# Will this change to a Trainium2 kernel pass its check?

The kernel runs 3 model parts in a row (bertl, mixerl, mpt1b) on the 8 cores of one Trainium2 chip. It is written with Tile and Bass and kept as a source tree under src/, which a build step joins into one file. The check builds it, runs it in the instruction-level simulator with the race detector on, and compares the outputs with a reference. The source before the change passes.

## The change

~~~diff
--- a/src/common/output.py
+++ b/src/common/output.py
@@ -1,10 +1,10 @@
 from src.common.ctx import BF
 ROW = {0: 16, 1: 16, 2: 8}
 def buffers(k):
-    return [k.nc.dram_tensor(f"every{i}", list(o.shape), BF, addr_space="Shared") for i, o in enumerate(k.outs)]
-def gather_rows(link, dst, src, i, hold=False, group=None):
-    return link.gather(dst, src, "R (j q) c -> S (j R q) c", hold=hold, group=group, q=ROW[i])
-def store(k, i, rows, cols=slice(None), act=False):
+    return [k.nc.dram_tensor(f"every{i}", list(o.shape), BF, addr_space="Shared") for i, o in enumerate(k.outs[:2])]
+def gather_rows(link, dst, src, i):
+    return link.gather(dst, src, "R (j q) c -> S (j R q) c", q=ROW[i])
+def store(k, out, src, act=False):
     with k.tc.If((k.pid_both if act else k.pid) == 0):
-        (k.nc.scalar if act else k.nc.sync).dma_start(out=k.outs[i][rows, cols], in_=k.every[i][rows, cols])
+        (k.nc.scalar if act else k.nc.sync).dma_start(out=out, in_=src)
 
--- a/src/mixerl/channelnorm.py
+++ b/src/mixerl/channelnorm.py
@@ -19,10 +19,10 @@
         kept = keep(0, marks[0])
         mean, r, _, m = norms.moments(k, ln, 96, EPS, *marks)
         for n in range(2):
-            m = norms.center(k, s.dve, a["n1"][:, c[n]], pair[:96, n, :], mean, r, m, kept)
+            m = norms.center(k, s.dve, a["n1"][:, c[n]], a["x1m"][:, c[n]], mean, r, m, kept)
         s.ends(full[3], a["ot"], a["y0A"], a["ident"])
-        s.ends(kept, a["x1m"], pair)
-        s.ends(m, ln, a["n1"], pair)
+        s.ends(kept, pair)
+        s.ends(m, ln, a["n1"], a["x1m"])
 def flip(k):
     a = k.a
     parts = [(slice(32 * i, 32 * i + 32), a[f"n1T{i}"][:]) for i in range(3)]
--- a/src/mpt1b/plan.py
+++ b/src/mpt1b/plan.py
@@ -16,6 +16,8 @@
     PLAN[f"prp{_i}"] = (100864 + 1024 * _i, (128, 512), BF, 5, 5)
     PLAN[f"ppart{_i}"] = (109056 + 1024 * _i, (128, 512), BF, 5, 5)
 for _i in range(2):
+    PLAN[f"all_y2a{_i}"] = (10240 + 3072 * _i, (128, 1536), BF, 5, 5)
+    PLAN[f"all_y2b{_i}"] = (16384 + 1024 * _i, (128, 512), BF, 5, 5)
     PLAN[f"y2a{_i}"] = (67584 + 3072 * _i, (16, 1536), BF, 5, 5)
     PLAN[f"y2b{_i}"] = (73728 + 1024 * _i, (16, 512), BF, 5, 5)
 
--- a/src/schedule.py
+++ b/src/schedule.py
@@ -53,7 +53,8 @@
 def rows_out(k, link, i, first, last, src):
     output.gather_rows(link, k.every[i][128 * first : 128 * last, :], src, i)
 def store_tile(k, i, j):
-    output.store(k, i, slice(128 * j, 128 * j + 128))
+    tile = slice(128 * j, 128 * j + 128)
+    output.store(k, k.outs[i][tile, :], k.every[i][tile, :])
 def first_link(k):
     a = k.a
     with Link(k, "attention", 5, [a[n][:] for n in ("recvA", "recvB", "allxA0", "allxA1", "allxA2")]) as link:
@@ -76,12 +77,12 @@
     outs = [a[n][:] for n in ("allxB", *(f"rp{j}" for j in range(6)), "ht", "ot")]
     with Link(k, "tokens", 8, [*outs, k.every[0][0:768, :]]) as link:
         mpt1b_loads.up(k)
-        for c, m in [(0, 0), (0, 1), (0, 2), (0, 3), (1, 0)]:
+        for c, m in [(0, 0), (0, 1), (0, 2), (0, 3), (1, 0), (1, 1), (1, 2)]:
             up(k, "wu", f"allxA{c}", f"hidA{c}", m, "bertl")
         outproj.project_b(k)
         early = link.group(4)
         for j in range(6):
-            for c, m in {0: [(1, 1)], 1: [(1, 2)], 2: [(1, 3), (2, 0), (2, 1)], 3: [(2, 2), (2, 3)]}.get(j, []):
+            for c, m in {1: [(1, 3)], 2: [(2, 0), (2, 1)], 3: [(2, 2), (2, 3)]}.get(j, []):
                 up(k, "wu", f"allxA{c}", f"hidA{c}", m, "bertl", drips=1)
             if j == 1:
                 outproj.flip_b(k)
@@ -169,7 +170,7 @@
 def fourth_link(k):
     a = k.a
     copies = iter([*((1, j) for j in range(4)), *((0, j) for j in range(6, 10)), (1, 4), (1, 5)])
-    with Link(k, "mpt", 13, [a[f"prp{i}"][:] for i in range(8)] + [k.every[1][512:768, :], k.every[2][:, :]]) as link:
+    with Link(k, "mpt", 13, [a[f"prp{i}"][:] for i in range(8)] + [k.every[1][512:768, :]] + [a[f"all_y2{p}{g}"][:] for p in "ab" for g in range(2)]) as link:
         for m in range(8):
             mlp.up(k, a[f"pwu{m // 4}"], a["palln"], a["phid"], m, None, 0, wm=m % 4)
             k.stream.drip(m < 4)
@@ -190,7 +191,8 @@
     g, n = mpt1b.PIECES[i]
     mpt1b_finish.finish(k, i)
     if n >= 2:
-        rows, cols = slice(128 * g, 128 * g + 128), slice(0, 1536) if n == 2 else slice(1536, 2048)
-        output.gather_rows(link, k.every[2][rows, cols], k.a[f"y2{'a' if n == 2 else 'b'}{g}"][:], 2)
-        output.store(k, 2, rows, cols, act=(g, n) == (0, 3))
+        part, cols = ("a", slice(0, 1536)) if n == 2 else ("b", slice(1536, 2048))
+        gathered = k.a[f"all_y2{part}{g}"][:]
+        output.gather_rows(link, gathered, k.a[f"y2{part}{g}"][:], 2)
+        output.store(k, k.outs[2][128 * g : 128 * g + 128, cols], gathered, act=(g, n) == (0, 3))
 
~~~

## Review

The diff moves the last output's gathers from the DRAM buffer k.every[2] into four new SBUF tiles all_y2a and all_y2b, changes the channel-norm centre operand, and moves up calls in the tokens link. This look, from the schedule hunks, asks what runs in what order around fourth_link and the finish pieces.

~~~text
$ cat -n src/schedule.py | sed -n '114,193p'
114	        tokenmix.down(k)
115	        link.scatter(a["ot"][:], a["o2"][:], "R (S q) j c -> S (j q) (R c)", hold=True, S=8, q=16)
116	def third_link(k):
117	    a = k.a
118	    outs = ("alln0", "alln1", "alln2", *(f"mrp{j}" for j in range(6)), *(f"rp{j}" for j in range(6, 10)), "palln")
119	    with Link(k, "channels", 10, [*(a[n][:] for n in outs), k.every[0][768:1280, :], k.every[1][0:512, :]]) as link:
120	        for j in (8, 9):
121	            down(k, "wd", "hidB", j - 6, f"part{j}")
122	        channelnorm.norm(k)
123	        k.stream.drip(2)
124	        warm(k, 10, 0)
125	        channelnorm.flip(k)
126	        for c in range(3):
127	            link.gather(a[f"alln{c}"][:], a[f"n1T{c}"][:], "R p k t -> S p R k t")
128	        channelnorm.keep(k)
129	        warm(k, 14, 0)
130	        behind = link.group(4)
131	        for j in range(6, 10):
132	            send_part(k, link, f"rp{j}", f"part{j}", behind)
133	        early = link.group(3)
134	        folds, copies = iter(range(16)), iter(range(6))
135	        def unit(name, n_folds, drips=0):
136	            if isinstance(name, tuple):
137	                up(k, "cwu", f"alln{name[0]}", f"mhid{name[0]}", name[1], "mixerl", drips)
138	            else:
139	                down(k, "cwd", f"mhid{name // 2}", name % 2, f"mpart{name}", drips)
140	                if name < 4:
141	                    send_part(k, link, f"mrp{name}", f"mpart{name}", early if name < 3 else None)
142	            for j in islice(copies, drips):
143	                store_tile(k, 0, j)
144	            for _ in range(n_folds):
145	                fold.fold(k, next(folds))
146	        for c in range(2):
147	            for m in range(4):
148	                unit((c, m), 1, drips=c)
149	        unit((2, 0), 1, drips=1)
150	        for j in range(4):
151	            unit(j, 1, drips=j < 3)
152	        for m in range(1, 4):
153	            unit((2, m), 1)
154	        unit(4, 0, drips=1)
155	        finish.finish(k, 0, lambda made: norm.norm(k, made))
156	        unit(5, 0)
157	        secondnorm.add_kept(k, "B")
158	        norm.flip(k)
159	        link.gather(a["palln"][:], a["pnT"][:], "R p k t -> S p R k t")
160	        last = link.group(2)
161	        for j in (4, 5):
162	            send_part(k, link, f"mrp{j}", f"mpart{j}", last)
163	        rows_out(k, link, 1, 0, 4, a["y1"][0:64])
164	        mpt1b_finish.odd_rows(k)
165	        secondnorm.add_up(k, "B", [6, 7, 8, 9])
166	        secondnorm.second_norm(k, "B")
167	        rows_out(k, link, 0, 6, 10, a["y0B"][:])
168	        warm(k, 4, 0)
169	def fourth_link(k):
170	    a = k.a
171	    copies = iter([*((1, j) for j in range(4)), *((0, j) for j in range(6, 10)), (1, 4), (1, 5)])
172	    with Link(k, "mpt", 13, [a[f"prp{i}"][:] for i in range(8)] + [k.every[1][512:768, :], k.every[2][:, :]]) as link:
173	        for m in range(8):
174	            mlp.up(k, a[f"pwu{m // 4}"], a["palln"], a["phid"], m, None, 0, wm=m % 4)
175	            k.stream.drip(m < 4)
176	            store_tile(k, *next(copies))
177	            if m == 3:
178	                finish.finish(k, 1)
179	                rows_out(k, link, 1, 4, 6, a["y1"][64:96])
180	        for i, (g, n) in enumerate(mpt1b.PIECES):
181	            if i in (1, 2):
182	                store_tile(k, *next(copies))
183	            mlp.down(k, a[f"pwd{n}"], a["phid"], g, a[f"ppart{i}"])
184	            link.scatter(a[f"prp{i}"][:], a[f"ppart{i}"][:], "R (S x) n -> S (R x) n", S=8)
185	            if i >= mpt1b.LAG:
186	                finish_piece(k, link, i - mpt1b.LAG)
187	        for i in range(len(mpt1b.PIECES) - mpt1b.LAG, len(mpt1b.PIECES)):
188	            finish_piece(k, link, i)
189	def finish_piece(k, link, i):
190	    g, n = mpt1b.PIECES[i]
191	    mpt1b_finish.finish(k, i)
192	    if n >= 2:
193	        rows, cols = slice(128 * g, 128 * g + 128), slice(0, 1536) if n == 2 else slice(1536, 2048)
~~~

The lines show fourth_link calling finish_piece, whose gather of the last output stands in the diff, past the end of this listing, while store_tile copies run earlier in the same link. From the plan hunk, this look asks which other tiles of this file take bytes 10240 to 18432.

~~~text
$ cat -n src/mpt1b/plan.py | sed -n '1,50p'
1	from src.common.ctx import BF, F32
2	PLAN = {
3	    "odd": (6144, (16, 2, 1024), BF, 4, 5),
4	    "palln": (127488, (128, 8, 8, 32), BF, 4, 5),
5	    "fold0": (137728, (128, 512), F32, 4, 4),
6	    "fold1": (139776, (128, 512), F32, 4, 4),
7	    "phid": (96768, (128, 8, 2, 128), BF, 5, 5),
8	    "pn": (117248, (96, 1024), BF, 5, 5),
9	    "pnT": (119296, (128, 8, 32), BF, 5, 5),
10	}
11	for _i, _at in enumerate((187904, 196096, 51200, 59392)):
12	    PLAN[f"pwd{_i}"] = (_at, (128, 8, 512), BF, 4, 5)
13	for _i in range(2):
14	    PLAN[f"pwu{_i}"] = (150016 + 16384 * _i, (128, 16, 512), BF, 2, 5)
15	for _i in range(8):
16	    PLAN[f"prp{_i}"] = (100864 + 1024 * _i, (128, 512), BF, 5, 5)
17	    PLAN[f"ppart{_i}"] = (109056 + 1024 * _i, (128, 512), BF, 5, 5)
18	for _i in range(2):
19	    PLAN[f"y2a{_i}"] = (67584 + 3072 * _i, (16, 1536), BF, 5, 5)
20	    PLAN[f"y2b{_i}"] = (73728 + 1024 * _i, (16, 512), BF, 5, 5)
~~~

The Link call takes a list of output tiles and a number, 13 for the mpt link. From the diff's Link and PLAN names, this look asks which files set PLAN entries and where the Link class is defined.

~~~text
$ grep -rnE 'PLAN|class Link|class Stream|def drip|def alloc|Shared' src
src/mpt1b/plan.py:2:PLAN = {
src/mpt1b/plan.py:12:    PLAN[f"pwd{_i}"] = (_at, (128, 8, 512), BF, 4, 5)
src/mpt1b/plan.py:14:    PLAN[f"pwu{_i}"] = (150016 + 16384 * _i, (128, 16, 512), BF, 2, 5)
src/mpt1b/plan.py:16:    PLAN[f"prp{_i}"] = (100864 + 1024 * _i, (128, 512), BF, 5, 5)
src/mpt1b/plan.py:17:    PLAN[f"ppart{_i}"] = (109056 + 1024 * _i, (128, 512), BF, 5, 5)
src/mpt1b/plan.py:19:    PLAN[f"y2a{_i}"] = (67584 + 3072 * _i, (16, 1536), BF, 5, 5)
src/mpt1b/plan.py:20:    PLAN[f"y2b{_i}"] = (73728 + 1024 * _i, (16, 512), BF, 5, 5)
src/bertl/plan.py:2:PLAN = {
src/bertl/plan.py:43:    PLAN["r_" + _n] = (67584 + 2048 * _i, (96, 1024), BF, 0, 4 if _n in ("gm", "bm") else 2)
src/bertl/plan.py:45:    PLAN[f"allxA{_i}"] = (88576 + 4096 * _i, (128, 8, 8, 32), BF, 0, 2)
src/bertl/plan.py:46:    PLAN[f"hidA{_i}"] = (203264 + 2048 * _i, (128, 4, 2, 128), BF, 2, 2)
src/bertl/plan.py:48:    PLAN[f"p{_i}"] = (109056 + 2048 * _i, (128, 2, 512), BF, 1, 1)
src/bertl/plan.py:49:PLAN["ls"] = (117248, (128, 512), F32, 1, 1)
src/bertl/plan.py:50:PLAN["rec"] = (119296, (128, 512), F32, 1, 1)
src/bertl/plan.py:52:    PLAN[f"x{_j}"] = (109056 + 2048 * _j, (128, 1024), BF, 0, 0)
src/bertl/plan.py:54:    PLAN[f"part{_j}"] = (109056 + 2048 * _j, (128, 1024), BF, 2, 3)
src/bertl/plan.py:55:    PLAN[f"rp{_j}"] = (121344 + 2048 * _j, (128, 1024), BF, 1, 3)
src/bertl/plan.py:57:    PLAN[f"part{6 + _j}"] = (43008 + 2048 * _j, (128, 1024), BF, 3, 4)
src/bertl/plan.py:58:    PLAN[f"rp{6 + _j}"] = (100864 + 2048 * _j, (128, 1024), BF, 4, 4)
src/schedule.py:26:    k.a = Arena(tc.nc, plan_of([plan.PLAN, bertl_plan.PLAN, mixerl_plan.PLAN, mpt1b_plan.PLAN]))
src/common/output.py:4:    return [k.nc.dram_tensor(f"every{i}", list(o.shape), BF, addr_space="Shared") for i, o in enumerate(k.outs)]
src/common/stream.py:2:class Stream:
src/common/stream.py:48:    def drip(self, n=1):
src/common/plan.py:2:PLAN = {
src/common/plan.py:14:    PLAN[_n] = (512 + 32 * _i, (128, _w), I32, 0, 0)
src/common/plan.py:15:PLAN["bias"] = (672, (128, 8), BF, 0, 5)
src/common/plan.py:16:PLAN["power"] = (640, (128, 1), F32, 0, 5)
src/common/plan.py:18:    PLAN[f"ln{_i}"] = (3616 + 96 * _i, (128, 24), F32, 0, 5)
src/common/exchange.py:2:class Link:
src/mixerl/plan.py:2:PLAN = {
src/mixerl/plan.py:20:    PLAN[f"n1T{_i}"] = (206848 + 512 * _i, (128, 8, 32), BF, 3, 4)
src/mixerl/plan.py:21:    PLAN[f"alln{_i}"] = (88576 + 4096 * _i, (128, 8, 8, 32), BF, 3, 4)
src/mixerl/plan.py:22:    PLAN[f"mhid{_i}"] = (109056 + 2048 * _i, (128, 4, 2, 128), BF, 4, 4)
src/mixerl/plan.py:24:    PLAN[f"mpart{_j}"] = (115200 + 2048 * _j, (128, 1024), BF, 4, 4)
src/mixerl/plan.py:25:    PLAN[f"mrp{_j}"] = (_at, (128, 1024), BF, 4, 4)
~~~

The grep pointed to four plan files, and src/mpt1b/plan.py places odd at 6144 with 4096 bytes, so it ends at 10240 where all_y2a0 begins. This look asks which entries in all plan files span 10240 to 18432 and the phases they carry, phase 4 and 5 above all.

~~~text
$ grep -rnE '\((BF|F32|[0-9_][0-9 +*_ij]*), \(|_at|for _|": \(' src
src/mpt1b/plan.py:3:    "odd": (6144, (16, 2, 1024), BF, 4, 5),
src/mpt1b/plan.py:4:    "palln": (127488, (128, 8, 8, 32), BF, 4, 5),
src/mpt1b/plan.py:5:    "fold0": (137728, (128, 512), F32, 4, 4),
src/mpt1b/plan.py:6:    "fold1": (139776, (128, 512), F32, 4, 4),
src/mpt1b/plan.py:7:    "phid": (96768, (128, 8, 2, 128), BF, 5, 5),
src/mpt1b/plan.py:8:    "pn": (117248, (96, 1024), BF, 5, 5),
src/mpt1b/plan.py:9:    "pnT": (119296, (128, 8, 32), BF, 5, 5),
src/mpt1b/plan.py:11:for _i, _at in enumerate((187904, 196096, 51200, 59392)):
src/mpt1b/plan.py:12:    PLAN[f"pwd{_i}"] = (_at, (128, 8, 512), BF, 4, 5)
src/mpt1b/plan.py:13:for _i in range(2):
src/mpt1b/plan.py:14:    PLAN[f"pwu{_i}"] = (150016 + 16384 * _i, (128, 16, 512), BF, 2, 5)
src/mpt1b/plan.py:15:for _i in range(8):
src/mpt1b/plan.py:16:    PLAN[f"prp{_i}"] = (100864 + 1024 * _i, (128, 512), BF, 5, 5)
src/mpt1b/plan.py:17:    PLAN[f"ppart{_i}"] = (109056 + 1024 * _i, (128, 512), BF, 5, 5)
src/mpt1b/plan.py:18:for _i in range(2):
src/mpt1b/plan.py:19:    PLAN[f"y2a{_i}"] = (67584 + 3072 * _i, (16, 1536), BF, 5, 5)
src/mpt1b/plan.py:20:    PLAN[f"y2b{_i}"] = (73728 + 1024 * _i, (16, 512), BF, 5, 5)
src/bertl/config.py:3:GROUPS = {"A": (range(6), 96), "B": (range(6, 10), 64)}
src/bertl/config.py:7:ROWS = {"A": ("s", "t", 0, 3), "B": ("s2", "t2", 1, 2)}
src/bertl/probs.py:12:    return 128 * sum(n for _, _, n in CHUNKS[c][0])
src/bertl/probs.py:19:        for _, key, queries, cols in _parts(c, r):
src/bertl/plan.py:3:    "part": (4384, (128, 10, 2, 2), F32, 0, 1),
src/bertl/plan.py:4:    "bv": (4544, (128, 128), BF, 0, 0),
src/bertl/plan.py:5:    "neg": (4800, (128, 10, 2), F32, 0, 0),
src/bertl/plan.py:6:    "wo": (34816, (128, 8, 1024), BF, 0, 2),
src/bertl/plan.py:7:    "hidB": (38912, (128, 4, 4, 128), BF, 3, 3),
src/bertl/plan.py:8:    "wu": (51200, (128, 8, 512), BF, 0, 3),
src/bertl/plan.py:9:    "wd": (59392, (128, 4, 1024), BF, 0, 3),
src/bertl/plan.py:10:    "recvA": (86016, (128, 8, 96), BF, 0, 1),
src/bertl/plan.py:11:    "recvB": (87552, (128, 8, 64), BF, 0, 2),
src/bertl/plan.py:12:    "y0B": (86016, (64, 1024), BF, 4, 5),
src/bertl/plan.py:13:    "allxB": (100864, (128, 8, 8, 64), BF, 0, 3),
src/bertl/plan.py:14:    "xT0": (129536, (128, 8, 640), BF, 0, 0),
src/bertl/plan.py:15:    "xT1": (139776, (128, 8, 640), BF, 0, 0),
src/bertl/plan.py:16:    "s": (133632, (128, 1024), F32, 1, 3),
src/bertl/plan.py:17:    "t": (137728, (128, 1024), F32, 1, 3),
src/bertl/plan.py:18:    "s2": (141824, (128, 1024), F32, 1, 4),
src/bertl/plan.py:19:    "x1TA": (206336, (128, 3, 8, 32), BF, 1, 1),
src/bertl/plan.py:20:    "t2": (145920, (128, 1024), F32, 2, 4),
src/bertl/plan.py:21:    "wq": (150016, (128, 8, 128), BF, 0, 0),
(125 lines in all)
~~~

The grep located class Link at line 2 of src/common/exchange.py. This look, from the number 13 and the added tiles in the diff's Link call, asks how the class counts its gathers, who waits on their arrival, and what the list of outputs is used for.

~~~text
$ cat -n src/common/exchange.py | sed -n '1,75p'
1	from src.common import layout
2	class Link:
3	    def __init__(self, k, name, sends, outs):
4	        self.k, self.name, self.n = k, name, 0
5	        self.guard = k.tc.collective(replica_groups=layout.GROUPS, shared_outs=outs, sems=sends)
6	    def __enter__(self):
7	        self.cc = self.guard.__enter__()
8	        self.k.link = self
9	        return self
10	    def __exit__(self, *exc):
11	        assert exc[0] or self.n == len(self.cc.sems), (self.name, self.n)
12	        return self.guard.__exit__(*exc)
13	    def group(self, n):
14	        self.n += 1
15	        return Group(self.cc.sems[self.n - 1], n)
16	    def _send(self, out, in_, hold, group, **word):
17	        group = group or self.group(1)
18	        inc = self.cc.remote_dma_broadcast_einops(out, in_, remote_sem=group.sem, **word)
19	        if group.add(inc, [out]) and hold is not None:
20	            self.cc.wait_inc(group.sem, group.total, acquire=group.outs, block_collective=hold)
21	        return group
22	    def landed(self, group):
23	        self.cc.wait_inc(group.sem, group.total, acquire=group.outs, block_collective=True)
24	    def scatter(self, out, in_, pattern, hold=False, group=None, **sizes):
25	        return self._send(out, in_, hold, group, rearrange=pattern, sizes=sizes or None)
26	    def gather(self, out, in_, pattern, hold=False, group=None, **sizes):
27	        return self._send(out, in_, hold, group, repeat=pattern, sizes=sizes or None)
28	class Group:
29	    def __init__(self, sem, n):
30	        self.sem, self.left, self.total, self.outs = sem, n, 0, []
31	    def add(self, inc, outs):
32	        self.left -= 1
33	        self.total += inc
34	        self.outs += outs
35	        return self.left == 0
~~~

The grep located class Stream with drip at line 48 of src/common/stream.py. The tokens hunk moves up calls with drips=1 and fourth_link drips too, so this look asks what a drip loads, onto which engine queue, and what it waits for.

~~~text
$ cat -n src/common/stream.py | sed -n '1,62p'
1	HEAD, DRIP = 12, 2
2	class Stream:
3	    def __init__(self, k):
4	        self.k, self.n, self.ring, self.waiting = k, 0, None, []
5	        self.rings = {n: [k.tc.alloc_semaphore(f"load{n}_{i}") for i in range(n)] for n in (HEAD, DRIP)}
6	        self.turns = dict.fromkeys(self.rings, 0)
7	        self.soft = k.tc.alloc_semaphore("load_soft")
8	        self.gate_sem, self.gates = k.tc.alloc_semaphore("gate"), 0
9	        self.use(HEAD)
10	    def use(self, ring):
11	        self.ring = ring
12	    def _next(self, ring, n=1):
13	        at = self.turns[ring]
14	        self.turns[ring] += n
15	        return [(at + i) % ring for i in range(n)]
16	    def load(self, tensor, parts, queue=None):
17	        k = self.k
18	        sem = self.soft if queue is k.nc.gpsimd else self.rings[self.ring][self._next(self.ring)[0]]
19	        self.n += 1
20	        with k.tc.tile_critical(name=f"load{self.n}", done={(sem, 16 * len(parts)): [tensor[:]]}):
21	            for out, src in parts:
22	                (queue or k.nc.sync).dma_start(out=out, in_=src).then_inc(sem, 16)
23	    def indirect(self, tensors, start):
24	        self.n += 1
25	        with self.k.tc.tile_critical(name=f"load{self.n}", done={(self.soft, 16): [t[:] for t in tensors]}):
26	            start().then_inc(self.soft, 16)
27	    def _pieces(self, tensor, src, c0):
28	        kt, m = tensor.shape[1], tensor.shape[2]
29	        rows = src[:, c0 : c0 + m].rearrange("(k p) m -> p k m", p=128)
30	        step = max(1, 1024 // m)
31	        return [(tensor[:, i : i + step, :], rows[:, i : i + step, :]) for i in range(0, kt, step)]
32	    def weight(self, tensor, src, c0=0):
33	        k, ring, pieces = self.k, self.rings[self.ring], self._pieces(tensor, src, c0)
34	        counts, done = [0] * len(ring), {}
35	        self.n += 1
36	        with k.tc.tile_critical(name=f"load{self.n}", done=done):
37	            for r, (out, rows) in zip(self._next(self.ring, len(pieces)), pieces):
38	                if counts[r]:
39	                    k.nc.sync.wait_ge(ring[r], counts[r])
40	                k.nc.sync.dma_start(out=out, in_=rows).then_inc(ring[r], 16)
41	                counts[r] += 16
42	            done.update({(ring[r], c): [tensor[:]] for r, c in enumerate(counts) if c})
43	    def row(self, tensor, src):
44	        self.load(tensor, [(tensor[:], src[:].unsqueeze(0).broadcast_to(list(tensor.shape)))])
45	    def later(self, src, columns, order):
46	        pieces = [iter(self._pieces(tensor, src, c0)) for tensor, c0 in columns]
47	        self.waiting += [(columns[i][0], *next(pieces[i])) for i in order]
48	    def drip(self, n=1):
49	        k = self.k
50	        for tensor, out, src in self.waiting[:n]:
51	            sem = self.rings[DRIP][self._next(DRIP)[0]]
52	            self.n += 1
53	            self.gates += 1
54	            with k.tc.tile_critical(name=f"load{self.n}", done={(sem, 16): [tensor[:]]}):
55	                k.nc.tensor.nop().then_inc(self.gate_sem, 1)
56	                k.nc.sync.wait_ge(self.gate_sem, self.gates)
57	                k.nc.sync.dma_start(out=out, in_=src).then_inc(sem, 16)
58	        del self.waiting[:n]
~~~

Stream.drip takes the next pieces off the waiting list that later fills, and the tokens hunk takes drips=1 away from (1,1) and (1,2), seven drips becoming five there. Exchange shows the listed outs passed as shared_outs; the plan grep was cut at 40 lines, so bytes 10240 to 18432 stay open. This look asks where later is called and where every drip is made.

~~~text
$ grep -rnE 'drip|\.later\(|stream\.use\(' src
src/mpt1b/loads.py:2:    k.stream.later(k.ins["mpt1b_w_up"], [(k.a["pwu0"], 0), (k.a["pwu1"], 512)], [0, 1] * 8)
src/mpt1b/loads.py:4:    k.stream.later(k.ins["mpt1b_w_down"], [(k.a[f"pwd{i}"], 512 * i) for i in range(4)], [2, 2, 3, 0, 1, 2, 3, 0, 1, 2, 3, 0, 1, 0, 1, 3])
src/schedule.py:44:def up(k, w, x, hid, m, layer, drips=0):
src/schedule.py:47:    k.stream.drip(drips)
src/schedule.py:48:def down(k, w, hid, j, part, drips=0):
src/schedule.py:50:    k.stream.drip(drips)
src/schedule.py:85:                up(k, "wu", f"allxA{c}", f"hidA{c}", m, "bertl", drips=1)
src/schedule.py:92:            down(k, "wd", f"hidA{j // 2}", j % 2, f"part{j}", drips=j < 4)
src/schedule.py:105:            up(k, "wu", "allxB", "hidB", m, "bertl", drips=2)
src/schedule.py:108:            down(k, "wd", "hidB", j - 6, f"part{j}", drips=j == 6)
src/schedule.py:113:        k.stream.drip()
src/schedule.py:123:        k.stream.drip(2)
src/schedule.py:135:        def unit(name, n_folds, drips=0):
src/schedule.py:137:                up(k, "cwu", f"alln{name[0]}", f"mhid{name[0]}", name[1], "mixerl", drips)
src/schedule.py:139:                down(k, "cwd", f"mhid{name // 2}", name % 2, f"mpart{name}", drips)
src/schedule.py:142:            for j in islice(copies, drips):
src/schedule.py:148:                unit((c, m), 1, drips=c)
src/schedule.py:149:        unit((2, 0), 1, drips=1)
src/schedule.py:151:            unit(j, 1, drips=j < 3)
src/schedule.py:154:        unit(4, 0, drips=1)
src/schedule.py:175:            k.stream.drip(m < 4)
src/common/stream.py:48:    def drip(self, n=1):
~~~

The grep shows two later calls, src/mpt1b/loads.py lines 2 and 4; pieces of 2 slices make 16 entries from line 2 (two tensors of 16 slices) and 16 from line 4 (four of 8). Drips are in src/schedule.py. This look, from lines 85 to 113 and the tokens hunk, asks how many drips run before the channels link and where the down list joins.

~~~text
$ cat -n src/schedule.py | sed -n '56,115p'
56	    output.store(k, i, slice(128 * j, 128 * j + 128))
57	def first_link(k):
58	    a = k.a
59	    with Link(k, "attention", 5, [a[n][:] for n in ("recvA", "recvB", "allxA0", "allxA1", "allxA2")]) as link:
60	        group_a(k)
61	        k.pid = k.nc.sync.partition_id()
62	        k.pid_both = k.nc.partition_id([EngineType.SP, EngineType.Activation])
63	        link.scatter(a["recvA"][:], a["mixA"][:], "R p S t -> S p R t")
64	        warm(k, 3, 3)
65	        outproj.project_a(k)
66	        group_b(k, lambda k: outproj.flip(k, "A"))
67	        for c in range(3):
68	            link.gather(a[f"allxA{c}"][:], a["x1TA"][:, c], "R p k t -> S p R k t")
69	        link.scatter(a["recvB"][:], a["mixB"][:], "R p S t -> S p R t")
70	        k.nc.scalar.preload_act_table_set("gelu_apprx_tanh_and_others")
71	        warm(k, 8, 0)
72	        residual.biases(k)
73	        residual.keep(k, "A")
74	def second_link(k):
75	    a = k.a
76	    outs = [a[n][:] for n in ("allxB", *(f"rp{j}" for j in range(6)), "ht", "ot")]
77	    with Link(k, "tokens", 8, [*outs, k.every[0][0:768, :]]) as link:
78	        mpt1b_loads.up(k)
79	        for c, m in [(0, 0), (0, 1), (0, 2), (0, 3), (1, 0)]:
80	            up(k, "wu", f"allxA{c}", f"hidA{c}", m, "bertl")
81	        outproj.project_b(k)
82	        early = link.group(4)
83	        for j in range(6):
84	            for c, m in {0: [(1, 1)], 1: [(1, 2)], 2: [(1, 3), (2, 0), (2, 1)], 3: [(2, 2), (2, 3)]}.get(j, []):
85	                up(k, "wu", f"allxA{c}", f"hidA{c}", m, "bertl", drips=1)
86	            if j == 1:
87	                outproj.flip_b(k)
88	                link.gather(a["allxB"][:], a["x1TB"][:], "R p k t -> S p R k t")
89	                consts.columns(k, "vecs1", "cols1", 6)
90	                consts.selectors(k)
91	                residual.keep(k, "B")
92	            down(k, "wd", f"hidA{j // 2}", j % 2, f"part{j}", drips=j < 4)
93	            send_part(k, link, f"rp{j}", f"part{j}", early if j < 4 else None)
94	        for m in range(2):
95	            up(k, "wu", "allxB", "hidB", m, "bertl")
96	        secondnorm.add_kept(k, "A")
97	        for tiles in ([0, 1, 2, 3], [4], [5]):
98	            secondnorm.add_up(k, "A", tiles)
99	        secondnorm.second_norm(k, "A")
100	        rows_out(k, link, 0, 0, 3, a["y0A"][0:48])
101	        tokennorm.norm(k)
102	        link.scatter(a["ht"][:], a["h"][:], "R (j q) (S c) -> S (R q) j c", hold=True, S=8, q=16)
103	        rows_out(k, link, 0, 3, 6, a["y0A"][48:96])
104	        for m in range(2, 4):
105	            up(k, "wu", "allxB", "hidB", m, "bertl", drips=2)
106	        warm(k, 4, 0)
107	        for j in (6, 7):
108	            down(k, "wd", "hidB", j - 6, f"part{j}", drips=j == 6)
109	        mpt1b_loads.down(k)
110	        gain.fold(k, "cwu", "cols1", mixerl.COL["g_c0"], mixerl.COL["b_c0"], mixerl.COL["b_c0up"], 0)
111	        warm(k, 5, 0)
112	        tokenmix.up(k)
113	        k.stream.drip()
114	        tokenmix.down(k)
115	        link.scatter(a["ot"][:], a["o2"][:], "R (S q) j c -> S (j q) (R c)", hold=True, S=8, q=16)
~~~

Old drips: 7 + 4 + 4 + 1 in tokens up to line 108, 1 at 113, 2 at 123, 4 + 1 + 3 + 1 in units, 4 at 175, together 32, equal to 16 + 16 pieces. With 5 for 7 it is 30, so two pieces remain. From Stream.waiting, this look asks whether anything else empties or asserts it, and who uses pwd and every.

~~~text
$ grep -rnE 'waiting|pwd|every\b|gather_rows|def center|class Arena|PIECES|LAG|x1m|\"pair\"' src
src/mpt1b/config.py:2:LAG = 3
src/mpt1b/config.py:3:PIECES = [(g, n) for g in range(2) for n in range(3)] + [(0, 3), (1, 3)]
src/mpt1b/plan.py:12:    PLAN[f"pwd{_i}"] = (_at, (128, 8, 512), BF, 4, 5)
src/mpt1b/finish.py:3:from src.mpt1b.config import PIECES
src/mpt1b/finish.py:19:    g, n = PIECES[i]
src/mpt1b/loads.py:4:    k.stream.later(k.ins["mpt1b_w_down"], [(k.a[f"pwd{i}"], 512 * i) for i in range(4)], [2, 2, 3, 0, 1, 2, 3, 0, 1, 2, 3, 0, 1, 0, 1, 3])
src/bertl/probs.py:3:LAG = 2
src/bertl/probs.py:54:    for i in range(len(steps) + LAG):
src/bertl/probs.py:58:        if i >= LAG:
src/bertl/probs.py:59:            c, r = steps[i - LAG]
src/bertl/probs.py:60:            add(k, c, r, *made[i - LAG])
src/bertl/probs.py:62:                due[min(i + 1, len(steps) + LAG - 1)] = c
src/schedule.py:28:    k.every = output.buffers(k)
src/schedule.py:54:    output.gather_rows(link, k.every[i][128 * first : 128 * last, :], src, i)
src/schedule.py:77:    with Link(k, "tokens", 8, [*outs, k.every[0][0:768, :]]) as link:
src/schedule.py:119:    with Link(k, "channels", 10, [*(a[n][:] for n in outs), k.every[0][768:1280, :], k.every[1][0:512, :]]) as link:
src/schedule.py:172:    with Link(k, "mpt", 13, [a[f"prp{i}"][:] for i in range(8)] + [k.every[1][512:768, :], k.every[2][:, :]]) as link:
src/schedule.py:180:        for i, (g, n) in enumerate(mpt1b.PIECES):
src/schedule.py:183:            mlp.down(k, a[f"pwd{n}"], a["phid"], g, a[f"ppart{i}"])
src/schedule.py:185:            if i >= mpt1b.LAG:
src/schedule.py:186:                finish_piece(k, link, i - mpt1b.LAG)
src/schedule.py:187:        for i in range(len(mpt1b.PIECES) - mpt1b.LAG, len(mpt1b.PIECES)):
src/schedule.py:190:    g, n = mpt1b.PIECES[i]
src/schedule.py:194:        output.gather_rows(link, k.every[2][rows, cols], k.a[f"y2{'a' if n == 2 else 'b'}{g}"][:], 2)
src/common/output.py:4:    return [k.nc.dram_tensor(f"every{i}", list(o.shape), BF, addr_space="Shared") for i, o in enumerate(k.outs)]
src/common/output.py:5:def gather_rows(link, dst, src, i, hold=False, group=None):
src/common/output.py:9:        (k.nc.scalar if act else k.nc.sync).dma_start(out=k.outs[i][rows, cols], in_=k.every[i][rows, cols])
src/common/arena.py:26:class Arena:
src/common/stream.py:4:        self.k, self.n, self.ring, self.waiting = k, 0, None, []
src/common/stream.py:47:        self.waiting += [(columns[i][0], *next(pieces[i])) for i in order]
src/common/stream.py:50:        for tensor, out, src in self.waiting[:n]:
src/common/stream.py:58:        del self.waiting[:n]
src/common/norms.py:16:def center(k, line, out, src, mean, r, *after):
src/mixerl/channelnorm.py:16:            return s.act.mark(nc.scalar.copy(out=a["x1m"][:, c[n]], in_=pair[:96, n, :]))
src/mixerl/channelnorm.py:24:        s.ends(kept, a["x1m"], pair)
src/mixerl/channelnorm.py:39:        m = s.dve.mark(k.nc.vector.tensor_tensor(out=a["x1m"][:], in0=a["x1m"][:], in1=a["r_bcd"][:], op=ALU.add))
src/mixerl/channelnorm.py:40:        s.ends(m, a["x1m"], a["r_bcd"])
src/mixerl/plan.py:12:    "x1m": (183808, (96, 1024), F32, 3, 4),
src/mixerl/finish.py:23:            m = s.dve.mark(nc.vector.tensor_tensor(out=a["y1"][rows, c], in0=a.pairs[pair][rows, n, :], in1=a["x1m"][rows, c], op=ALU.add))
src/mixerl/finish.py:26:        s.ends(m, a["x1m"], a.pairs[pair])
~~~

Only lines 4, 47, 50 and 58 of Stream touch waiting, so nothing else empties or asserts it; the order list in loads.py ends 1, 3, leaving the last pieces of pwd1 and pwd3. Line 183 reads both. From class Arena at src/common/arena.py line 26, this look asks how tiles sharing bytes are owned and whether an unwritten one is caught.

~~~text
$ cat -n src/common/arena.py | sed -n '1,70p'
1	from src.common.ctx import BF, F32, I32
2	BASE = 16512
3	SIZE = 212800
4	BYTES = {BF: 2, F32: 4, I32: 4}
5	def plan_of(layers):
6	    plan = {}
7	    for rows in layers:
8	        for name, row in rows.items():
9	            assert name not in plan, name
10	            plan[name] = row
11	    return plan
12	def check(plan):
13	    spans = []
14	    for name, (off, shape, dt, first, last) in plan.items():
15	        size = BYTES[dt]
16	        for n in shape[1:]:
17	            size *= n
18	        assert off % 32 == 0 and off + size <= SIZE, (name, off, size)
19	        spans.append((off, off + size, first, last, name))
20	    spans.sort()
21	    for i, (lo, hi, first, last, name) in enumerate(spans):
22	        for lo2, hi2, first2, last2, name2 in spans[i + 1 :]:
23	            if lo2 >= hi:
24	                break
25	            assert last < first2 or last2 < first, f"{name} [{lo}, {hi}) and {name2} [{lo2}, {hi2}) share bytes in one phase"
26	class Arena:
27	    def __init__(self, nc, plan):
28	        check(plan)
29	        self.nc, self.plan, self.placed = nc, plan, {}
30	        self.pairs = [nc.alloc_psum_tensor(f"pair{i}", [128, 2, 512], F32) for i in range(4)]
31	    def __getitem__(self, name):
32	        if name not in self.placed:
33	            off, shape, dt, _, _ = self.plan[name]
34	            self.placed[name] = self.nc.alloc_sbuf_tensor_at(name, list(shape), dt, offset=BASE + off)
35	        return self.placed[name]
36	    def bank(self, i):
37	        return self.pairs[i // 2][:, i % 2, :]
~~~

Arena places tiles at fixed offsets; check, lines 21 to 25, asserts that tiles sharing bytes have disjoint phases, and nothing there catches an unwritten tile. The all_y2 tiles live in phase 5 at bytes 10240 to 18432. This look, from that assert and line 183, asks which plan entries end in phase 5, and which slices the down product reads.

~~~text
$ grep -rnE ', 5\)|5 if|def down|rhs=|moving' src
src/mpt1b/norm.py:18:                mm = nc.tensor.matmul(bank[:, n * 64 : (n + 1) * 64], lhsT=a["pn"][:64, f : f + 128], rhs=a["ident"][:64, :64], start=True, stop=True)
src/mpt1b/plan.py:3:    "odd": (6144, (16, 2, 1024), BF, 4, 5),
src/mpt1b/plan.py:4:    "palln": (127488, (128, 8, 8, 32), BF, 4, 5),
src/mpt1b/plan.py:7:    "phid": (96768, (128, 8, 2, 128), BF, 5, 5),
src/mpt1b/plan.py:8:    "pn": (117248, (96, 1024), BF, 5, 5),
src/mpt1b/plan.py:9:    "pnT": (119296, (128, 8, 32), BF, 5, 5),
src/mpt1b/plan.py:12:    PLAN[f"pwd{_i}"] = (_at, (128, 8, 512), BF, 4, 5)
src/mpt1b/plan.py:14:    PLAN[f"pwu{_i}"] = (150016 + 16384 * _i, (128, 16, 512), BF, 2, 5)
src/mpt1b/plan.py:16:    PLAN[f"prp{_i}"] = (100864 + 1024 * _i, (128, 512), BF, 5, 5)
src/mpt1b/plan.py:17:    PLAN[f"ppart{_i}"] = (109056 + 1024 * _i, (128, 512), BF, 5, 5)
src/mpt1b/plan.py:19:    PLAN[f"y2a{_i}"] = (67584 + 3072 * _i, (16, 1536), BF, 5, 5)
src/mpt1b/plan.py:20:    PLAN[f"y2b{_i}"] = (73728 + 1024 * _i, (16, 512), BF, 5, 5)
src/mpt1b/finish.py:12:                full = s.pe.mark(nc.tensor.matmul(bank, lhsT=odd, rhs=a["y1"][:64, c], start=True, stop=True))
src/mpt1b/finish.py:23:        full = s.pe.mark(nc.tensor.matmul(bank, lhsT=a["s16"][:], rhs=a[f"prp{i}"][:], start=True, stop=True))
src/mpt1b/loads.py:3:def down(k):
src/bertl/secondnorm.py:12:                mm = nc.tensor.matmul(a.pairs[SUMS][:rows, n, :], lhsT=a["ident"][:rows, :rows], rhs=part[:, n * 512 : (n + 1) * 512], start=i == 0, stop=False)
src/bertl/secondnorm.py:22:                mm = nc.tensor.matmul(bank, lhsT=a["sel" + g][:, j - tiles[0], :], rhs=rhs, start=False, stop=j == tiles[-1])
src/bertl/inproj.py:14:            mm = nc.tensor.matmul(bank[:, n * 128 : (n + 1) * 128], lhsT=x[:, f::8], rhs=a["ident"][:], start=True, stop=True)
src/bertl/inproj.py:28:def project(k, w, b, c0, n, dve=(), bank=None, stops=(2, 5)):
src/bertl/inproj.py:34:        mm = nc.tensor.matmul(bank, lhsT=a[w][:, f, :], rhs=a[f"xT{b}"][:, f, c0 : c0 + n], start=f == 0, stop=f == 7)
src/bertl/inproj.py:59:            nc.tensor.matmul(out, lhsT=lhsT, rhs=a["wv"][:, f, :], start=f == 0, stop=False)
src/bertl/inproj.py:60:        mm = nc.tensor.matmul(out, lhsT=a["ones"][:], rhs=a["bv"][:], start=False, stop=True)
src/bertl/probs.py:20:            mm = nc.tensor.matmul(a.pairs[i][:, h, cols], lhsT=a[f"k{h}"][:, 128 * key : 128 * key + 128], rhs=a[f"q{h}"][:, queries], start=True, stop=True)
src/bertl/probs.py:33:            mm = nc.tensor.matmul(a.bank(bank + h)[:, cols], lhsT=lhsT, rhs=a[f"p{slot}"][:, h, cols], start=first, stop=last)
src/bertl/plan.py:12:    "y0B": (86016, (64, 1024), BF, 4, 5),
src/bertl/outproj.py:14:            mm = nc.tensor.matmul(bank, lhsT=a["recv" + g][:, r, :], rhs=a["wo"][:, r, n * 512 : (n + 1) * 512], start=r == 0, stop=r == 7)
src/bertl/attention.py:11:    s.dve.wait(s.pe.mark(nc.tensor.matmul(out, lhsT=a["vecs0"][:], rhs=a["ident"][:22, :22], start=True, stop=True)))
src/bertl/attention.py:20:        k.nc.tensor.matmul(a.bank(bank).rearrange("p (a b) -> p a b", a=4), lhsT=a["ones"][:], rhs=rhs, start=True, stop=True)
src/bertl/scores.py:18:                mm = nc.tensor.matmul(out, lhsT=lhsT, rhs=rhs, start=True, stop=True)
src/bertl/scores.py:38:        mm = nc.tensor.matmul(a.bank(i)[:, t * 128 : (t + 1) * 128], lhsT=a["nm"][:, 5 * b + i0 + t, :], rhs=a["ident"][:], start=True, stop=True)
src/schedule.py:48:def down(k, w, hid, j, part, drips=0):
src/schedule.py:161:        for j in (4, 5):
src/schedule.py:171:    copies = iter([*((1, j) for j in range(4)), *((0, j) for j in range(6, 10)), (1, 4), (1, 5)])
src/common/flip.py:8:            mm = nc.tensor.matmul(banks[half][:, n * rows : (n + 1) * rows], lhsT=src[:, f * 128 : (f + 1) * 128], rhs=a["ident"][:rows, :rows], start=True, stop=True)
src/common/warm.py:8:            mm = nc.tensor.matmul(out, lhsT=a["ones"][:], rhs=rhs, start=True, stop=True)
src/common/mlp.py:14:            mm = nc.tensor.matmul(bank, lhsT=w[:, f, wm * 128 : (wm + 1) * 128], rhs=x[:, :, f, :], start=f == 0, stop=f == kt - 1)
src/common/mlp.py:22:def down(k, w, hid, j, part):
src/common/mlp.py:30:                mm = nc.tensor.matmul(bank, lhsT=hid[:, f, j, :], rhs=w[:, f, n * 512 : (n + 1) * 512], start=f == 0, stop=f == kt - 1)
src/common/consts.py:41:        m = s.pe.mark(nc.tensor.matmul(out, lhsT=a[vecs][:], rhs=a["ident"][:at, :at], start=True, stop=True))
src/common/plan.py:3:    "ident": (0, (128, 128), BF, 0, 5),
(55 lines in all)
~~~

The entries ending in phase 5 leave 10240 to 18432 free in the printed files; src/mixerl/plan.py went unprinted past the cut. Line 30 of src/common/mlp.py reads w[:, f, ...] up to kt, and kt's setting is unprinted. From the channelnorm hunk, this look asks what orders the copies into x1m before center, and whether kept follows every reader of pair.

~~~text
$ cat -n src/mixerl/channelnorm.py | sed -n '1,42p'
1	from src.common import norms
2	from src.common.ctx import ALU
3	from src.common.flip import flip_rows
4	from src.common.section import Section
5	from src.mixerl.config import EPS
6	def norm(k):
7	    nc, a = k.nc, k.a
8	    ln, pair = a["ln5"], a.pairs[3]
9	    with Section(k, "channel_norm") as s:
10	        c, full = [slice(n * 512, (n + 1) * 512) for n in range(2)], []
11	        for x, last in (("y0A", False), ("ot", True)):
12	            for n in range(2):
13	                full.append(s.pe.mark(nc.tensor.matmul(pair[:96, n, :], lhsT=a["ident"][:96, :96], rhs=a[x][:, c[n]], start=not last, stop=last)))
14	        def keep(n, *after):
15	            s.act.wait(*after)
16	            return s.act.mark(nc.scalar.copy(out=a["x1m"][:, c[n]], in_=pair[:96, n, :]))
17	        marks = [norms.half_stats(k, ln, 0, pair[:96, 0, :], full[2])]
18	        marks.append(norms.half_stats(k, ln, 1, pair[:96, 1, :], keep(1, full[3])))
19	        kept = keep(0, marks[0])
20	        mean, r, _, m = norms.moments(k, ln, 96, EPS, *marks)
21	        for n in range(2):
22	            m = norms.center(k, s.dve, a["n1"][:, c[n]], pair[:96, n, :], mean, r, m, kept)
23	        s.ends(full[3], a["ot"], a["y0A"], a["ident"])
24	        s.ends(kept, a["x1m"], pair)
25	        s.ends(m, ln, a["n1"], pair)
26	def flip(k):
27	    a = k.a
28	    parts = [(slice(32 * i, 32 * i + 32), a[f"n1T{i}"][:]) for i in range(3)]
29	    with Section(k, "flip_c") as s:
30	        marks = flip_rows(k, a["n1"][:], 96, 3, parts)
31	        for i in range(3):
32	            for m in marks[i]:
33	                s.makes(m, a[f"n1T{i}"])
34	                s.ends(m, a.pairs[3])
35	        s.ends(s.pe.last(), a["n1"], a["ident"])
36	def keep(k):
37	    a = k.a
38	    with Section(k, "keep_m") as s:
39	        m = s.dve.mark(k.nc.vector.tensor_tensor(out=a["x1m"][:], in0=a["x1m"][:], in1=a["r_bcd"][:], op=ALU.add))
40	        s.ends(m, a["x1m"], a["r_bcd"])
~~~

Channelnorm lines 15 to 22 show center receiving kept as its last argument, and keep(1) preceding kept on the activation engine; kept waits for marks[0], while no printed line makes it follow the statistics of half 1. That stays open. The count of drips weighs more: 30 for 32 pieces. Does the check report a read of pieces that were never loaded?

## Verdict

1. The change moves bertl up calls (1,1) and (1,2) out of the dripping loop, gathers output 2 into SBUF tiles, and centres from x1m.
2. Loads: src/mpt1b/loads.py lines 2 and 4 queue 16 + 16 = 32 pieces. Before, drips were 7 + 4 + 4 + 1 + 1 (tokens), 2 + 4 + 1 + 3 + 1 (channels), 4 (mpt): 32. Now the first term is 5, so 30. A grep over src showed no other drip and nothing else emptying or asserting waiting.
3. The list is first in, first out, and its order ends 1, 3. The last pieces of pwd1 and pwd3 (slices 6 and 7 of 8) are therefore never loaded. Schedule line 183 hands both tiles to mlp.down, whose line 30 multiplies w[:, f]; kt there was not printed, likely 8. The bytes of pwd3's piece, 65536 to 67584, belonged to wd (59392 + 8192 = 67584).
4. all_y2: odd ends at 6144 + 4096 = 10240; the printed phase 5 entries avoid 10240 to 18432. src/mixerl/plan.py is open; Arena's check would assert on tiles that share bytes in one phase.
5. Link mpt: 8 scatters + 1 + 4 gathers = 13 still; the gather into SBUF is likely sound, its library lines unread.
6. Channelnorm: center takes kept, so x1m is likely ordered. Ending pair at kept may omit the half 1 statistics; open, but flip_c reads n1, made afterwards.
7. Step 3 weighs most: the read meets bytes never loaded.

Forecast: bad read.

## The check

~~~text
tile_stack_bertl_mixerl_mpt1b.py: 41 modules, 1415 lines
E   concourse.bass_interp.WorkerFailure: Worker process crashed during simulation: 1 (exit code 1), 2 (exit code 1), 3 (exit code 1), 4 (exit code 1), 5 (exit code 1), 6 (exit code 1), 7 (exit code 1), 8 (exit code 1)
E   Worker 1 raised RuntimeError: Attempt to read data for sbuf tensor timed_kernel/pwd1_1936 (id: 116) accessed memory that's potentially conflicting with
E     - timed_kernel/x1TB_1467 (debug: Some(OpDebugInfo(OpDebugInfoData { op_name: None, tensorizer_id: None, filename: Some("tile_stack_bertl_mixerl_mpt1b.py"), lineno: Some(474), bass_funcname: Some("common_arena__Arena.__getitem__"), kernel_name: Some("test_tile_stack_bertl_mixerl_mpt1b:timed_kernel"), 
E    [len(self.mem_ids) = 185]
E   caused by RuntimeError: in instruction I-3046: OpDebugInfo(OpDebugInfoData { op_name: None, tensorizer_id: None, filename: Some("tile_stack_bertl_mixerl_mpt1b.py"), lineno: Some(854), bass_funcname: Some("common_mlp__down"), kernel_name: Some("test_tile_stack_bertl_mixerl_mpt1b:timed_kernel"), 
E   (The other workers' errors are in this exception's `raised`, and on stderr.)
1 failed
~~~

## Finding the cause

The check did report such a read: Worker 1 met pwd1 conflicting with x1TB at common_mlp__down. This look, from those two names, asks where x1TB lies against pwd1, what kt is in mlp, and how the drips of the changed loop read now in src/schedule.py.

~~~text
$ grep -rnE 'x1TB|kt\b|drips=|def later' src
src/bertl/plan.py:39:    "x1TB": (202240, (128, 8, 64), BF, 2, 2),
src/schedule.py:44:def up(k, w, x, hid, m, layer, drips=0):
src/schedule.py:48:def down(k, w, hid, j, part, drips=0):
src/schedule.py:86:                up(k, "wu", f"allxA{c}", f"hidA{c}", m, "bertl", drips=1)
src/schedule.py:89:                link.gather(a["allxB"][:], a["x1TB"][:], "R p k t -> S p R k t")
src/schedule.py:93:            down(k, "wd", f"hidA{j // 2}", j % 2, f"part{j}", drips=j < 4)
src/schedule.py:106:            up(k, "wu", "allxB", "hidB", m, "bertl", drips=2)
src/schedule.py:109:            down(k, "wd", "hidB", j - 6, f"part{j}", drips=j == 6)
src/schedule.py:136:        def unit(name, n_folds, drips=0):
src/schedule.py:149:                unit((c, m), 1, drips=c)
src/schedule.py:150:        unit((2, 0), 1, drips=1)
src/schedule.py:152:            unit(j, 1, drips=j < 3)
src/schedule.py:155:        unit(4, 0, drips=1)
src/common/stream.py:28:        kt, m = tensor.shape[1], tensor.shape[2]
src/common/stream.py:31:        return [(tensor[:, i : i + step, :], rows[:, i : i + step, :]) for i in range(0, kt, step)]
src/common/stream.py:45:    def later(self, src, columns, order):
src/common/mlp.py:10:    kt, n = x.shape[2], 8 * x.shape[3]
src/common/mlp.py:13:        for f in range(kt):
src/common/mlp.py:14:            mm = nc.tensor.matmul(bank, lhsT=w[:, f, wm * 128 : (wm + 1) * 128], rhs=x[:, :, f, :], start=f == 0, stop=f == kt - 1)
src/common/mlp.py:25:    kt = hid.shape[1]
src/common/mlp.py:29:            for f in range(kt):
src/common/mlp.py:30:                mm = nc.tensor.matmul(bank, lhsT=hid[:, f, j, :], rhs=w[:, f, n * 512 : (n + 1) * 512], start=f == 0, stop=f == kt - 1)
~~~

The lines settle it: x1TB starts at 202240, and pwd1 at 196096 plus 6 slices of 1024 bytes is 202240, so its last piece still holds x1TB. kt at line 25 of src/common/mlp.py is hid.shape[1], 8 for phid. The patch gives back the two drips with the downs of j 0 and 1. Does the kernel pass with all 32 pieces queued and dripped?

The message names a read of pwd1 that meets bytes last written as x1TB, in common_mlp__down. pwd1 starts at 196096, and its last piece, slices 6 and 7, at 196096 + 6 x 1024 = 202240, where x1TB lies. src/mpt1b/loads.py queues 16 + 16 = 32 pieces, and Stream.drip sends the first of those waiting. The change moved up calls (1,1) and (1,2) to the loop without drips, so the drips fell from 7 + 4 + 4 + 1 + 1 + 2 + 4 + 1 + 3 + 1 + 4 = 32 to 30. The order list ends 1, 3, so the last pieces of pwd1 and pwd3 stayed in waiting, and src/common/mlp.py line 30 read all 8 slices.

~~~diff
--- a/src/schedule.py
+++ b/src/schedule.py
@@ -90,7 +90,7 @@
                 consts.columns(k, "vecs1", "cols1", 6)
                 consts.selectors(k)
                 residual.keep(k, "B")
-            down(k, "wd", f"hidA{j // 2}", j % 2, f"part{j}", drips=j < 4)
+            down(k, "wd", f"hidA{j // 2}", j % 2, f"part{j}", drips=2 if j < 2 else j < 4)
             send_part(k, link, f"rp{j}", f"part{j}", early if j < 4 else None)
         for m in range(2):
             up(k, "wu", "allxB", "hidB", m, "bertl")
~~~

The kernel likely passes: the tokens loop drips 5 + 2 + 2 + 1 + 1 = 11 pieces again, the total is 32, and pwd1 and pwd3 are loaded whole. The remaining risk is the part of the change whose lines were not all read, the gathers into SBUF and the end of pair in channelnorm.

~~~text
tile_stack_bertl_mixerl_mpt1b.py: 41 modules, 1415 lines
Relative error of output 0 in the simulator: 3.098e-03
Relative error of output 1 in the simulator: 4.505e-03
Relative error of output 2 in the simulator: 5.262e-03
1 passed
~~~

## Why

In src/schedule.py the change moved the up calls (1,1) and (1,2) to a loop without drips, so the drips fell from 32 to 30. src/mpt1b/loads.py queues 16 + 16 pieces in Stream.waiting and its order list ends 1, 3, so the last pieces of pwd1 and pwd3 were never loaded. The loop around line 30 of src/common/mlp.py covers all 8 slices, and Worker 1 reported pwd1 conflicting with x1TB, which starts at 202240, where the missing piece of pwd1 begins. The patch altered only the drips of line 93, and the kernel passed with the rest of the change in place. The printed message names pwd1; pwd3 is not shown failing separately. Among these versions, the two whose drips summed to the 32 queued pieces passed, and the one with 30 failed.

Read before the verdict: src/schedule.py:114-193, src/mpt1b/plan.py:1-50, src/common/exchange.py:1-75, src/common/stream.py:1-62, src/schedule.py:56-115, src/common/arena.py:1-70, src/mixerl/channelnorm.py:1-42.
